# Will this change to a Trainium2 kernel pass its check?

The kernel runs 3 model parts in a row (starcoder3, gmlpb, pe) on the 8 cores of one Trainium2 chip. It is written with Tile and Bass and kept as a source tree under src/, which a build step joins into one file. The check builds it, runs it in the instruction-level simulator with the race detector on, and compares the outputs with a reference. The source before the change passes.

## The change

~~~diff
--- a/src/pe/mlp.py
+++ b/src/pe/mlp.py
@@ -8,9 +8,10 @@
         pe.wait(s.m["e", "w_up"], *(s.m["eh2", t] for t in range(TILES)))
         for k in range(8):
             last = pe.e.matmul(ps[:, :T], lhsT=s.ew["w_up"][:, k, m * 128 : (m + 1) * 128], rhs=s.eh2[:, k], start=k == 0, stop=k == 7)
+            if (m, k) in ((0, 7), (1, 3)):
+                steps = next(spread)
         blocks.append((b, ps[:, :T], pe.mark(last)))
-        if m < 2:
-            s.m["spread"] = next(spread)
+    s.m["spread"] = steps
     rstd, shift = s.espread[:, 0], s.espread[:, 1]
     dve.wait(*s.m["spread"], s.m["egw"])
     for m, (b, ps, done) in enumerate(blocks):
~~~

## Review

The change moves next(spread) from after the marks of blocks 0 and 1 into the matmul loop at (m, k) of (0, 7) and (1, 3). The question is what src/pe/mlp.py holds around this loop: where spread comes from, and where its steps run against the marks.

~~~text
$ cat -n src/pe/mlp.py | sed -n '1,70p'
1	from src.common.fold import window
2	from src.common.kit import ALU, ACT
3	from src.pe.config import PIECES, T, TILES
4	def up(s, ring, spread):
5	    pe, act, dve, blocks = s.pe, s.act, s.dve, []
6	    for m in range(4):
7	        b, ps = ring.take(pe)
8	        pe.wait(s.m["e", "w_up"], *(s.m["eh2", t] for t in range(TILES)))
9	        for k in range(8):
10	            last = pe.e.matmul(ps[:, :T], lhsT=s.ew["w_up"][:, k, m * 128 : (m + 1) * 128], rhs=s.eh2[:, k], start=k == 0, stop=k == 7)
11	        blocks.append((b, ps[:, :T], pe.mark(last)))
12	        if m < 2:
13	            s.m["spread"] = next(spread)
14	    rstd, shift = s.espread[:, 0], s.espread[:, 1]
15	    dve.wait(*s.m["spread"], s.m["egw"])
16	    for m, (b, ps, done) in enumerate(blocks):
17	        i, tmp = s.etmp.take(dve)
18	        dve.wait(done)
19	        for c in [slice(128 * t, 128 * t + 128) for t in range(TILES)] if m == 3 else [slice(0, T)]:
20	            x = dve.mark(dve.e.tensor_tensor(tmp[:, 0, c], ps[:, c], rstd[:, c], ALU.mult))
21	            dve.wait(x)
22	            last = dve.mark(dve.e.scalar_tensor_tensor(tmp[:, 1, c], shift[:, c], s.egw[:, m, 0:1], tmp[:, 0, c], ALU.mult, ALU.add))
23	            act.wait(last)
24	            mark = act.mark(act.e.activation(s.ehid[:, m, c], tmp[:, 1, c], ACT.Gelu_apprx_tanh, bias=s.egw[:, m, 1:2], scale=1.0))
25	            s.m["ehid", c.start // 128] = mark
26	        ring.give(b, x)
27	        s.etmp.give(i, mark)
28	def scale(s):
29	    dve = s.dve
30	    dve.wait(s.m["e", "w_down"], s.m["els_m"], s.m["eb_down"])
31	    for k in range(4):
32	        s.m["e", "w_down"] = dve.mark(dve.e.tensor_tensor(s.ew["w_down"][:, k], s.ew["w_down"][:, k], s.elm, ALU.mult))
33	    s.m["ebd"] = dve.mark(dve.e.tensor_tensor(s.ebd, s.ebd, s.elm[:48], ALU.mult))
34	def residual(s):
35	    x = s.ex2s.rearrange("p R f -> p (R f)")
36	    s.dve.wait(s.m["ex2s"], s.m["ebd"])
37	    s.m["ex2b"] = s.dve.mark(s.dve.e.tensor_tensor(x, x, s.ebd, ALU.add))
38	def down(s, ring):
39	    pe, marks = s.pe, []
40	    for j, c in enumerate(PIECES):
41	        for t in range(TILES):
42	            b, ps = ring.take(pe)
43	            ps = ps[:, : c.stop - c.start]
44	            pe.wait(s.m["e", "w_down"], s.m["ehid", t])
45	            for k in range(4):
46	                last = pe.e.matmul(ps, lhsT=s.ehid[:, k, t * 128 : (t + 1) * 128], rhs=s.ew["w_down"][:, k, c], start=k == 0, stop=k == 3)
47	            done = pe.mark(last)
48	            clock = s.dve if t % 2 else s.act
49	            clock.wait(done, *s.m["block1_over"])
50	            out = s.epart[:, t, c]
51	            mark = clock.mark(clock.e.copy(out, ps) if clock is s.act else clock.e.tensor_copy(out, ps))
52	            ring.give(b, mark)
53	            marks.append(mark)
54	        s.m["egot", j] = s.exchange.scatter(f"edn{j}", s.egot[:, :, c], s.epart[:, :, c], "R (S p) i f -> S (R p) i f", marks)
55	def seed(s, ring):
56	    s.m["y2"] = []
57	    for c in PIECES:
58	        b, ps = ring.take(s.pe)
59	        s.pe.wait(s.m["ex2b"], s.m["comb"])
60	        s.pe.e.matmul(ps[:48, : c.stop - c.start], lhsT=s.c["ident"][:48, :48], rhs=s.ex2s.rearrange("p R f -> p (R f)")[:, c], start=True, stop=False)
61	        s.m["y2"].append((b, ps[:48, : c.stop - c.start]))
62	def own(s, j, ring, clock):
63	    pe, js = s.pe, PIECES[j]
64	    b, ps = s.m["y2"][j]
65	    pe.wait(s.m["egot", j])
66	    for t in range(TILES):
67	        last = pe.e.matmul(ps, lhsT=window(s, t, 48), rhs=s.egot[:, t, js], start=False, stop=t == TILES - 1)
68	    clock.wait(pe.mark(last))
69	    mark = clock.mark(clock.e.copy(s.y2[:, js], ps) if clock is s.act else clock.e.tensor_copy(s.y2[:, js], ps))
70	    ring.give(b, mark)
~~~

The lines show that spread is an argument of up, that each next(spread) ran after pe.mark(last) at line 11, and that line 15 spreads its last value into dve.wait. They do not show what its steps emit. Where is the generator defined and passed in, and what touches espread?

~~~text
$ grep -rnE spread src
src/pe/mlp.py:4:def up(s, ring, spread):
src/pe/mlp.py:13:            s.m["spread"] = next(spread)
src/pe/mlp.py:14:    rstd, shift = s.espread[:, 0], s.espread[:, 1]
src/pe/mlp.py:15:    dve.wait(*s.m["spread"], s.m["egw"])
src/pe/order.py:76:    spread = out.statistics(s, [B(5), B(6)])
src/pe/order.py:80:    mlp.up(s, B(1, 2, 3, 4), spread)
src/pe/plan.py:20:    s.espread = under(f.at_ - f.first, "espread", [128, 2, T])
src/pe/out.py:57:    steps = norm.spread(s, vals, s.ehilo, s.erows, s.espread, rings)
src/common/norm.py:37:def spread(s, vals, hilo, rows, out, rings):
~~~

The grep shows the chain: src/pe/order.py line 76 makes spread from out.statistics, src/pe/out.py line 57 calls norm.spread, and src/common/norm.py line 37 defines it. What does each step of norm.spread issue, on which engines, and where does it yield?

~~~text
$ cat -n src/common/norm.py | sed -n '1,80p'
1	from src.common.kit import I32, ALU, AX, EPS
2	SEED, C0, C1 = float(0x5F1FFFF9), 1.68191391, 0.703952253
3	def root(s, v, y, ready):
4	    s.dve.wait(ready)
5	    s.pool.wait(s.dve.mark(s.dve.e.tensor_scalar(v, v, EPS, None, ALU.add)), s.m["half"])
6	    half = s.half[v.base_partition() : v.base_partition() + v.shape[0], : v.shape[1]]
7	    return s.pool.mark(s.pool.e.tensor_tensor(y, v, half, ALU.pow))
8	def rsqrt1(s, v, y, t, w):
9	    d = s.dve
10	    chain = lambda ins: d.wait(d.mark(ins))
11	    d.e.tensor_scalar(w[:, 0:1], v, -C1, -C1 * EPS, ALU.mult, ALU.add)
12	    d.e.tensor_scalar(w[:, 1:2], v, -0.5, -0.5 * EPS, ALU.mult, ALU.add)
13	    chain(d.e.tensor_scalar(v, v, EPS, None, ALU.add))
14	    chain(d.e.tensor_scalar(t.bitcast(I32), v.bitcast(I32), 1, None, ALU.logical_shift_right))
15	    chain(d.e.tensor_scalar(y.bitcast(I32), t.bitcast(I32), -1.0, SEED, ALU.mult, ALU.add))
16	    for i, c0 in enumerate((C0, 1.5)):
17	        chain(d.e.tensor_scalar(t, y, w[:, i : i + 1], y, ALU.mult, ALU.mult))
18	        chain(d.e.scalar_tensor_tensor(y, t, c0, y, ALU.add, ALU.mult))
19	def finish1(s, got, c, width, arrived):
20	    d = s.dve
21	    d.wait(arrived)
22	    chain = lambda ins: d.wait(d.mark(ins))
23	    chain(d.e.tensor_reduce(c[:, 0:2], got.rearrange("p R t -> p t R"), AX.X, ALU.add))
24	    chain(d.e.tensor_scalar(c[:, 0:2], c[:, 0:2], 1.0 / width, None, ALU.mult))
25	    chain(d.e.scalar_tensor_tensor(c[:, 2:3], c[:, 0:1], c[:, 0:1], c[:, 1:2], ALU.mult, ALU.subtract))
26	    chain(d.e.tensor_scalar(c[:, 2:3], c[:, 2:3], -1.0, 0.0, ALU.mult, ALU.max))
27	    rsqrt1(s, c[:, 2:3], c[:, 3:4], c[:, 4:5], c[:, 5:7])
28	def finish(s, got, tot, small, n, width, arrived):
29	    d = s.dve
30	    d.wait(arrived)
31	    d.wait(d.mark(d.e.tensor_reduce(tot, got.rearrange("p R i t -> p i t R"), AX.X, ALU.add)))
32	    d.wait(d.mark(d.e.tensor_scalar(tot, tot, 1.0 / width, None, ALU.mult)))
33	    var, y, t = (small[:, i, :n] for i in range(3))
34	    d.wait(d.mark(d.e.tensor_tensor(t, tot[:, :, 0], tot[:, :, 0], ALU.mult)))
35	    d.wait(d.mark(d.e.tensor_tensor(var, tot[:, :, 1], t, ALU.subtract)))
36	    d.wait(root(s, var, y, d.mark(d.e.tensor_scalar(var, var, 0.0, None, ALU.max))))
37	def spread(s, vals, hilo, rows, out, rings):
38	    dve, pe, act, tiles = s.dve, s.pe, s.act, vals.shape[1]
39	    dve.wait(dve.mark(dve.e.tensor_copy(hilo[:, :, :, 0], vals)))
40	    split = dve.mark(dve.e.tensor_tensor(hilo[:, :, :, 1], vals, hilo[:, :, :, 0], ALU.subtract))
41	    marks, n = [split, split], tiles * 128
42	    def evacuate(j, last, dst, src, b):
43	        clock = (dve, act)[j]
44	        clock.wait(pe.mark(last))
45	        marks[j] = clock.mark(clock.e.tensor_copy(dst, src) if clock is dve else clock.e.copy(dst, src))
46	        rings[j].give(b, marks[j])
47	    yield
48	    for j in range(2):
49	        b, ps = rings[j].take(pe)
50	        pe.wait(split)
51	        for t in range(tiles):
52	            last = pe.e.matmul(ps[:2, t * 128 : (t + 1) * 128], lhsT=hilo[:, t, j], rhs=s.c["ident"], start=True, stop=True)
53	        evacuate(j, last, rows[:, j], ps[:2, :n], b)
54	    yield
55	    for j in range(2):
56	        b, ps = rings[j].take(pe)
57	        pe.wait(marks[j])
58	        evacuate(j, pe.e.matmul(ps[:, :n], lhsT=s.c["ones"][:2, :], rhs=rows[:, j], start=True, stop=True), out[:, j], ps[:, :n], b)
59	    yield marks
~~~

The grep also named src/pe/out.py line 57 as the place that wraps norm.spread. What does out.statistics issue before it hands the steps on, and does it run the first of them?

~~~text
$ cat -n src/pe/out.py | sed -n '20,80p'
20	    act.wait(x2, s.m.get(("ex2", t - 1)))
21	    s.m["ex2", t] = act.mark(act.e.activation(s.ejunk, s.ex2[:, t], ACT.Square, accum_out=s.est[:, t, 1:2]))
22	def send_stats(s):
23	    s.m["est"] = s.exchange.gather("est", s.egot_st, s.est, "R p i t -> S p R i t", [s.m["ex2", t] for t in range(TILES)])
24	def send_residual(s):
25	    s.m["ex2s"] = s.exchange.scatter("ex2", s.ex2s, s.ex2, "R (S p) i f -> S (i p) R f", [s.m["ex2", t] for t in range(TILES)])
26	def send_x2(s, t, ring):
27	    pe, g, c = s.pe, s.vec_at[N + "g_m"], slice(128 * t, 128 * t + 128)
28	    b, ps = ring.take(pe)
29	    pe.wait(s.m["ex2", t])
30	    done = pe.mark(pe.e.transpose(half(ps)[:, :128], s.ex2[:, t], s.c["ident"]))
31	    s.dve.wait(done)
32	    gain = s.vec_cols[:, g : g + 8][:, s.ds(s.pid["dve"], 1)]
33	    mark = s.dve.mark(s.dve.e.tensor_scalar(s.ehown[:, c], half(ps)[:, :128], gain, None, ALU.mult))
34	    ring.give(b, mark)
35	    s.m["eh2", t] = s.exchange.gather(f"eh{t}", s.eh2[:, :, c], s.ehown[:, c], "R p t -> S p R t", [mark])
36	def weight_sums(s, ring):
37	    pe, dve, g = s.pe, s.dve, s.vec_at[N + "g_m"]
38	    both = s.vec_cols[:, g : g + 16].rearrange("p (v k) -> p k v", v=2)
39	    ready = dve.mark(dve.e.tensor_copy(s.egb, both))
40	    b, ps = ring.take(pe)
41	    pe.wait(ready, s.m["e", "w_up"])
42	    for m in range(4):
43	        for k in range(8):
44	            last = pe.e.matmul(ps[:, 2 * m : 2 * m + 2], lhsT=s.ew["w_up"][:, k, m * 128 : (m + 1) * 128], rhs=s.egb[:, k], start=k == 0, stop=k == 7)
45	    done = pe.mark(last)
46	    dve.wait(done)
47	    dve.wait(dve.mark(dve.e.tensor_copy(s.egw, ps[:, :8].rearrange("p (m v) -> p m v", m=4))))
48	    ring.give(b, (dve, dve.n))
49	    u = s.vec_at[N + "b_up"]
50	    s.m["egw"] = dve.mark(dve.e.tensor_tensor(s.egw[:, :, 1], s.egw[:, :, 1], s.vec_cols[:, u : u + 4], ALU.add))
51	def statistics(s, rings):
52	    dve = s.dve
53	    norm.finish(s, s.egot_st, s.etot, s.esmall, TILES, D, s.m["est"])
54	    mean, rstd, vals = s.etot[:, :, 0], s.esmall[:, 1], s.evals
55	    dve.e.tensor_copy(vals[:, :, 0], rstd)
56	    dve.wait(dve.mark(dve.e.scalar_tensor_tensor(vals[:, :, 1], mean, -1.0, rstd, ALU.mult, ALU.mult)))
57	    steps = norm.spread(s, vals, s.ehilo, s.erows, s.espread, rings)
58	    next(steps)
59	    return steps
~~~

The grep named src/pe/order.py lines 76 and 80, where spread is created and handed to mlp.up with B(1, 2, 3, 4); line 76 passes B(5) and B(6). What stands on the engines before and after mlp.up?

~~~text
$ cat -n src/pe/order.py | sed -n '40,110p'
40	        if u < 6:
41	            attend.scores(s, u, sr)
42	            attend.start(s, u, sr)
43	            if u:
44	                fill(s, 3)
45	            else:
46	                own(2, B(1), s.act)
47	                down.send_rows(s, 2)
48	        if 1 <= u < 7:
49	            attend.finish(s, u - 1)
50	        if u == 1:
51	            qkv.turn_v(s, small)
52	        if u in (4, 6, 8):
53	            attend.product(s, u // 2 - 2, mr)
54	            attend.send(s, u // 2 - 2)
55	        if u > 5:
56	            fill(s, (2, 4, 2)[u - 6])
57	        if 2 <= u < 8:
58	            attend.turn(s, u - 2, tr)
59	    s.preload(ACT.Gelu_apprx_tanh)
60	    own_ring, out_ring, x_ring = B(0, 1), B(2, 3), B(4)
61	    fill(s, 5)
62	    down.settle(s)
63	    down.send(s, 4)
64	    out.weight_sums(s, B(4))
65	    enter.add_bias(s)
66	    for t in range(3):
67	        out.tile(s, t, out_ring)
68	        fill(s, 4)
69	        if t < 2:
70	            out.send_x2(s, t, x_ring)
71	    out.send_stats(s)
72	    out.send_x2(s, 2, x_ring)
73	    mlp.scale(s)
74	    own(3, own_ring, s.act)
75	    fill(s, 99)
76	    spread = out.statistics(s, [B(5), B(6)])
77	    down.settle(s)
78	    down.send_rows(s, 3, [s.m["eh2", 2]])
79	    down.send(s, 5, after=s.m["eh2", 2])
80	    mlp.up(s, B(1, 2, 3, 4), spread)
81	    out.send_residual(s)
82	    mlp.residual(s)
83	    own(4, own_ring, s.act)
84	    down.send_rows(s, 4)
85	    mlp.down(s, B(4, 5, 6, 7))
86	    y2_ring = B(2, 3, 4)
87	    mlp.seed(s, y2_ring)
88	    own(5, own_ring)
89	    down.send_rows(s, 5)
90	    for j, clock in enumerate((s.act, s.dve, s.act)):
91	        warm.keep(s, 2, 6)
92	        mlp.own(s, j, y2_ring, clock)
~~~

Line 11 of src/pe/mlp.py calls pe.mark on a matmul that the change may separate from its mark by other instructions. Where in src/ are mark, wait, take and give defined?

~~~text
$ grep -rnE 'def (mark|wait|take|give|B|window)\b|^class ' src
src/common/clock.py:1:class Count:
src/common/clock.py:10:class Clock(Count):
src/common/clock.py:14:    def wait(self, *marks):
src/common/clock.py:25:    def mark(self, ins):
src/common/clock.py:27:class Ring:
src/common/clock.py:30:    def take(self, clock):
src/common/clock.py:40:    def give(self, i, *marks):
src/common/arena.py:4:class Arena:
src/common/arena.py:21:class Region:
src/common/arena.py:24:    def take(self, name, shape, dtype=BF):
src/common/banks.py:2:class Banks:
src/common/banks.py:8:class BankRing:
src/common/banks.py:11:    def take(self, clock):
src/common/banks.py:18:    def give(self, i, *marks):
src/common/stream.py:3:class Stream:
src/common/state.py:6:class State:
src/common/fold.py:11:def window(s, i, rows):
src/common/exchange.py:5:class Exchange:
src/common/softmax.py:4:class Rings:
src/build.py:43:class Module:
~~~

src/common/norm.py lines 42 to 59 show that both steps after the first yield mark their own matmuls with pe.mark and let dve or act wait for that mark; in the diff the step at (0, 7) comes before the mark of block 0's last matmul. How do mark and wait in src/common/clock.py count, and when is the increment attached?

~~~text
$ cat -n src/common/clock.py | sed -n '1,60p'
1	class Count:
2	    def __init__(self, tc, name):
3	        self.name, self.sem, self.n = name, tc.alloc_semaphore(name), 0
4	    def add(self, ins, by=1):
5	        ins.then_inc(self.sem, by)
6	        return self.expect(by)
7	    def expect(self, by):
8	        self.n += by
9	        return (self, self.n)
10	class Clock(Count):
11	    def __init__(self, tc, engine, name):
12	        super().__init__(tc, name)
13	        self.e, self.seen = engine, {}
14	    def wait(self, *marks):
15	        for mark in marks:
16	            if mark is None:
17	                continue
18	            if isinstance(mark, list):
19	                self.wait(*mark)
20	                continue
21	            count, n = mark
22	            if self.seen.get(count.name, 0) < n:
23	                self.e.wait_ge(count.sem, n)
24	                self.seen[count.name] = n
25	    def mark(self, ins):
26	        return self.add(ins)
27	class Ring:
28	    def __init__(self, slots):
29	        self.slots, self.credit, self.n = slots, [[] for _ in slots], 0
30	    def take(self, clock):
31	        i, slot, marks = self.open()
32	        clock.wait(*marks)
33	        return i, slot
34	    def open(self):
35	        i = self.n % len(self.slots)
36	        self.n += 1
37	        marks, self.credit[i] = self.credit[i], None
38	        assert marks is not None, "the slot's last readers come later in the program"
39	        return i, self.slots[i], marks
40	    def give(self, i, *marks):
41	        self.credit[i] = [*(self.credit[i] or []), *marks]
~~~

src/common/clock.py lines 4 to 9 number a mark when mark is called, but the increment sits on the instruction. Hazards: (a) mark counts swapped around (0, 7), so dve and act may leave early; (b) a foreign matmul inside block 1's accumulation; (c) banks 5 and 6; (d) engine cycles. The grep named Banks and BankRing in src/common/banks.py lines 2 to 18 as the source of ring.take and ring.give. Which bank does take hand out, what wait does it place on the tensor engine, and what does give record?

~~~text
$ cat -n src/common/banks.py | sed -n '1,40p'
1	from src.common.kit import BF
2	class Banks:
3	    def __init__(self, arena):
4	        self.ap = [b[:, :] for b in arena.banks]
5	        self.credit = [[] for _ in self.ap]
6	    def ring(self, *ids):
7	        return BankRing(self, ids)
8	class BankRing:
9	    def __init__(self, banks, ids):
10	        self.banks, self.ids, self.n = banks, ids, 0
11	    def take(self, clock):
12	        i = self.ids[self.n % len(self.ids)]
13	        self.n += 1
14	        marks, self.banks.credit[i] = self.banks.credit[i], None
15	        assert marks is not None, "the bank's last reader comes later in the program"
16	        clock.wait(*marks)
17	        return i, self.banks.ap[i]
18	    def give(self, i, *marks):
19	        self.banks.credit[i] = [*(self.banks.credit[i] or []), *marks]
20	def half(bank):
21	    return bank.bitcast(BF)
~~~

src/common/banks.py lines 11 to 19 hand a bank out with waits on its last readers. For hazards (a) and (d), the marks of one engine share one Count. Where in src/ are the Clock objects built, and does any site other than Count.add increment them or clear them?

~~~text
$ grep -rnE 'Clock\(|then_inc|wait_ge|sem_clear|Count\(' src
src/common/clock.py:5:        ins.then_inc(self.sem, by)
src/common/clock.py:10:class Clock(Count):
src/common/clock.py:23:                self.e.wait_ge(count.sem, n)
src/common/stream.py:6:        self.lanes = [Count(tc, f"lane{i}") for i in range(RING)]
src/common/state.py:11:        self.pe = Clock(tc, nc.tensor, "pe")
src/common/state.py:12:        self.act = Clock(tc, nc.scalar, "act")
src/common/state.py:13:        self.dve = Clock(tc, nc.vector, "dve")
src/common/state.py:14:        self.pool = Clock(tc, nc.gpsimd, "pool")
src/common/state.py:15:        self.sp = Clock(tc, nc.sync, "sp")
src/common/vectors.py:14:    count = Count(s.tc, "vec_rows")
src/common/exchange.py:8:        self.lanes = [Count(tc, f"sent{i}") for i in range(LANES)]
src/common/exchange.py:16:        arrived = Count(self.tc, "x_" + name)
src/common/exchange.py:23:        arrived = Count(self.tc, "x_" + name)
src/common/exchange.py:41:        arrived = Count(self.tc, "x_" + name)
src/common/exchange.py:46:                self.pool.e.wait_ge(count.sem, n)
src/common/exchange.py:58:                self.pool.e.nop().then_inc(lane.sem, most - engines)
src/common/exchange.py:60:                self.pool.e.nop().then_inc(arrived.sem, total)
src/star/order.py:95:    raw = Count(s.tc, "tables_raw")
~~~

The grep shows src/common/state.py lines 11 to 15 building one Clock per engine. src/pe/order.py lines 40 to 92 were read, but they call fill and own without defining them. For (c): where do fill and own come from?

~~~text
$ cat -n src/pe/order.py | sed -n '1,40p'
1	from src.common import consts, warm
2	from src.common.kit import ACT
3	from src.pe import attend, enter, mlp, out, plan, qkv
4	from src.star import down
5	from src.star.order import fill
6	def run(s):
7	    B = s.banks.ring
8	    own = lambda j, ring, clock=s.dve: down.own(s, j, range(5), ring, clock)
9	    consts.build_late(s)
10	    s.preload(ACT.Exp)
11	    qkv.tables(s, B(1, 2))
12	    own(1, s.down_ring)
13	    fill(s, 18)
14	    enter.own_columns(s, s.pid["pool"])
15	    down.settle(s)
16	    down.send(s, 2, after=s.m["all1", 0])
17	    down.load(s, 4, [s.m["all1", 0]])
18	    plan.load(s, ("w_o", "w_up"), ())
19	    plan.store_y1(s)
20	    down.load(s, 5)
21	    plan.load(s, ("w_down",), ())
22	    plan.load_scale(s, s.els, "ls_a", None)
23	    plan.load_scale(s, s.elm, "ls_m", None)
24	    plan.load_scale(s, s.ebd, "b_down", None)
25	    enter.normalise(s, [B(i) for i in (1, 2, 3, 4)])
26	    down.send_rows(s, 0)
27	    down.send_rows(s, 1)
28	    fill(s, 2)
29	    down.settle(s)
30	    down.send(s, 3)
31	    big, small = B(1, 2), B(3, 4)
32	    sr, tr, mr = B(0, 2), B(3, 4), B(1)
33	    k, q = qkv.block(s, "w_k", big), qkv.block(s, "w_q", big)
34	    qkv.evacuate(s, "w_k", k, big, small)
35	    v = qkv.block(s, "w_v", big)
36	    qkv.evacuate(s, "w_q", q, big, small)
37	    qkv.evacuate(s, "w_v", v, big, small)
38	    fill(s, 4)
39	    for u in range(9):
40	        if u < 6:
~~~

For (c) the filler's bank is still unread: src/pe/order.py line 5 imports fill from src/star/order.py. For which ring does the filler run, and where is down_ring set?

~~~text
$ grep -rnE 'down_ring|filler|s\.fill|B\(' src/star/order.py
19:    s.turn_ring, s.unsettled = B(5, 6, 7), None
25:    wide, A, D = B(4, 5, 6, 7, 0, 1, 2, 3), s.act, s.dve
43:    accs = [B(j).take(s.pe) for j in range(3)]
62:            qkv.send_kv(s, 0, *next(qkv.block(s, 0, None, B(3))), B(3))
69:        qkv.evacuate(s, 0, j, *accs[j], B(j))
71:    accs = B(0, 1)
72:    s.score_ring, s.flip_ring, s.mix_ring = B(2, 3, 4), B(5, 6), B(7)
115:    wo = B(0, 1)
131:    ring = B(2, 3, 4)
132:    s.down_ring = B(5, 6, 7)
164:                _whole(s, down.partial(s, 0, t, s.down_ring, (s.dve, s.act)[t % 2]))
170:    _whole(s, down.partial(s, 0, 3, s.down_ring, s.dve))
173:    pos.turn(s, 0, B(1, 2))
180:    down.own(s, 0, range(4), s.down_ring, s.act, lambda ps, mark: enter.stats_in(s, ps, mark))
188:        yield from up.block(s, 3, m, s.down_ring)
192:        yield from down.partial(s, j, t, s.down_ring, s.act)
~~~

For (c) src/star/order.py lines 132, 188 and 192 put the filler on down_ring with banks 5, 6 and 7, and its next takers lie behind credits. Its down.partial and the down.settle of src/pe/order.py line 77 are in src/star/down.py. Do they leave a bank of down_ring uncredited or its reader unmarked before norm.spread takes banks 5 and 6?

~~~text
$ cat -n src/star/down.py | sed -n '26,71p'
26	def partial(s, j, t, ring, clock):
27	    pe = s.pe
28	    c = next(i for i, (f, n) in enumerate(CHUNKS) if f <= t < f + n)
29	    b, ps = ring.take(pe)
30	    pe.wait(s.m["hid", c], s.m["wd", j])
31	    for k in range(6):
32	        if k:
33	            yield
34	        last = pe.e.matmul(ps, lhsT=s.hid[:, k, t * 128 : (t + 1) * 128], rhs=s.wd[j][:, k], start=k == 0, stop=k == 5)
35	    done = pe.mark(last)
36	    def empty():
37	        over = (s.m["attention_over"], s.m["part_sent", j - SLOTS] if j > SLOTS else None)
38	        clock.wait(done, *over)
39	        out = s.part[j][:, t]
40	        mark = clock.mark(clock.e.copy(out, ps) if clock is s.act else clock.e.tensor_copy(out, ps))
41	        ring.give(b, mark)
42	        s.m["partial", j, t] = mark
43	    s.unsettled = empty
44	    yield
45	def settle(s):
46	    empty, s.unsettled = s.unsettled, None
47	    if empty:
48	        empty()
49	def send(s, j, t0=0, n=TILES, after=None):
50	    marks = [s.m["partial", j, t] for t in range(t0, t0 + n)]
51	    if (j, t0) == (0, 0):
52	        marks.append(s.exchange.signal("free", [s.m["residual_sent"], *s.m["h_read"]]))
53	    tiles = slice(t0, t0 + n)
54	    mark = s.exchange.scatter(f"dn{j}_{t0}", s.got[j][:, tiles], s.part[j][:, tiles], "R (S p) i f -> S (R p) i f", [*marks, after])
55	    s.m.setdefault(("got", j), []).append(mark)
56	    s.m.setdefault(("part_sent", j), []).append(s.exchange.read)
57	def own(s, j, tiles, ring, clock, stats=None):
58	    js, first, rows = slice(j * 512, (j + 1) * 512), 16 * tiles[0], 16 * (tiles[-1] + 1)
59	    res = s.x2s.rearrange("p R f -> p (R f)")[:rows, js]
60	    b, ps, mark = fold(s, s.got[j], tiles, rows, s.m["got", j], ring, res if clock is s.act else None, s.m["x2s"])
61	    clock.wait(stats(ps, mark) if stats else mark, *s.m["part_sent", 0])
62	    out, src = s.y0[first:rows, js], ps[first:rows]
63	    if clock is s.act:
64	        ins = clock.e.copy(out, src)
65	    else:
66	        clock.wait(s.m["x2s"])
67	        ins = clock.e.tensor_tensor(out, src, res[first:], ALU.add)
68	    done = clock.mark(ins)
69	    ring.give(b, done)
70	    s.m["folded", j, tiles[0]] = mark
71	    s.m["y0", j] = [*s.m.get(("y0", j), []), done]
~~~

src/star/down.py lines 35 to 47 show that a bank is credited after its evacuation, and src/pe/order.py line 77 settles before mlp.up at line 80, so (c) is closed. Hazard (a) fires on the lines of clock.py, norm.py and mlp.py: after (0, 7) the marks are numbered in another order than the matmuls issue. What does the check report on the changed kernel?

## Verdict

1. The change runs next(spread) before pe.mark(last) of block 0, and the second step inside block 1 after k = 3.
2. Before, block 0's matmul was marked first, so numbers followed tensor-engine order.
3. clock.py lines 4 to 9: mark raises n when called, while the increment sits on the given instruction. Let N be the pe count before block 0's mark. norm.py lines 48 to 53 now take N+1 for the j = 0 matmuls and N+2 for j = 1; mlp.py line 11 then gives N+3 to matmul (0, 7), issued ahead of both.
4. At run time (0, 7) raises the count to N+1 and j = 0 to N+2. dve, waiting for N+1 (norm.py line 44), may copy j = 0's PSUM rows while pe writes them; act, waiting for N+2, likewise reads j = 1's bank. Nothing else orders these pairs. This weighs most: a data race.
5. Block 0's own reader waits for N+3, later than needed: safe. The increments all come from pe in order, so a semaphore race is unlikely.
6. The step in block 1 is marked before (1, 7) issues and is numbered in order; its matmuls use banks 5 and 6, while the blocks of mlp.up use B(1, 2, 3, 4). It waits for dve and act copies queued before line 15: no cycle.
7. Bank credits: order.py line 77 settles before line 80.

Forecast: data race.

## The check

~~~text
tile_stack_starcoder3_gmlpb_pe.py: 40 modules, 1908 lines
E   concourse.bass_interp.WorkerRaceCondition: Worker process crashed during simulation: 2 (exit code 1), 3 (exit code 1), 4 (exit code 1), 5 (exit code 1), 6 (exit code 1), 7 (exit code 1), 8 (exit code 1)
E   Worker 2 raised bass_rust.PsumBankConflict: PSUM bank conflict (core 1): DVE READ(bank5) and the earlier Activation READ(bank5) both use PSUM bank 5, partitions 0-31, and nothing orders them: the earlier instruction is Activation instruction #193 and engine DVE is only synchronized with Activation instructions through #191. Two engines may not access one 2048-byte PSUM bank within the same 32-partition quadrant at the same time, reads included and whether or not their bytes overlap (here partitions 0-127 on Activation and 0-1 on DVE): the bank is one single-ported RAM per partition and the hardware does not arbitrate. On trn2 the NEFF runs to completion and NRT reports TRAINIUM_NC_ERROR_TYPE_PSUM_COLLISION (NRT_EXEC_COMPLETED_WITH_ERR, code 1004), a colliding read can return corrupted data and a colliding Activation or DVE write is mostly dropped; measured for every pairing of a PE write, an Activation read or write and a DVE read or write in one block, clean across quadrants and across banks. Order the two with a semaphore wait, or put them on different banks. (neuron-cc's sched
E   Prior Instruction I-21435 : ACT TensorCopy wait:S[pe]>=218 out=[dt.bfloat16@timed_kernel/part5_206_set+1024:[[2560, 128], [1, 512]]] in=[dt.float32@bank5_set:[[512, 128], [1, 512]]]  update:S[act]++1 layer=timed_kernel
E   Current Instruction I-24253 : DVE TensorCopy wait:S[pe]>=221 out=[dt.bfloat16@timed_kernel/erows_254_set:[[768, 2], [1, 384]]] in=[dt.float32@bank5_set:[[512, 2], [1, 384]]]  update:S[dve]++1 layer=timed_kernel
E   Prior READ AP: PhysicalAccessPattern(ap=[[512, 128], [1, 512]], offset=0, dtype=dt.float32, dynamic_ap_info=None, memref='bank5', memsetref='bank5_set', shape_register=None, bass_ap=None)
E   Current READ AP: PhysicalAccessPattern(ap=[[512, 2], [1, 384]], offset=0, dtype=dt.float32, dynamic_ap_info=None, memref='bank5', memsetref='bank5_set', shape_register=None, bass_ap=None)
E   Prior Instruction Traceback:
E     File "test_sim_stack_starcoder3_gmlpb_pe.py", line 1161, in test_tile_stack_starcoder3_gmlpb_pe
E       _rtest()
E     File "test_sim_stack_starcoder3_gmlpb_pe.py", line 867, in test_tile_stack_starcoder3_gmlpb_pe
E       _ret = tile_stack_starcoder3_gmlpb_pe_kernel(tc, ins, outs)
E     File "src/main.py:16, in tile_stack_starcoder3_gmlpb_pe_kernel
E       schedule__run(tc, {k: whole(v) for k, v in ins.items()}, [whole(o) for o in outs])
E     File "src/schedule.py:25, in schedule__run
E       pe_order__run(s)
E     File "src/pe/order.py:75, in pe_order__run
E       star_order__fill(s, 99)
E     File "src/star/order.py:196, in star_order__fill
E       next(s.bulk, None)
E     File "src/star/order.py:191, in star_order___bulk
E       star_down__settle(s)
E     File "src/star/down.py:48, in star_down__settle
E       empty()
E     File "src/star/down.py:40, in empty
E       mark = clock.mark(clock.e.copy(out, ps) if clock is s.act else clock.e.tensor_copy(out, ps))
E   Current Instruction Traceback:
E     File "test_sim_stack_starcoder3_gmlpb_pe.py", line 1161, in test_tile_stack_starcoder3_gmlpb_pe
E       _rtest()
E     File "test_sim_stack_starcoder3_gmlpb_pe.py", line 867, in test_tile_stack_starcoder3_gmlpb_pe
E       _ret = tile_stack_starcoder3_gmlpb_pe_kernel(tc, ins, outs)
E     File "src/main.py:16, in tile_stack_starcoder3_gmlpb_pe_kernel
E       schedule__run(tc, {k: whole(v) for k, v in ins.items()}, [whole(o) for o in outs])
E     File "src/schedule.py:25, in schedule__run
E       pe_order__run(s)
E     File "src/pe/order.py:80, in pe_order__run
E       pe_mlp__up(s, B(1, 2, 3, 4), spread)
E     File "src/pe/mlp.py:12, in pe_mlp__up
E       steps = next(spread)
E     File "src/common/norm.py:53, in common_norm__spread
E       evacuate(j, last, rows[:, j], ps[:2, :n], b)
E     File "src/common/norm.py:45, in evacuate
E       marks[j] = clock.mark(clock.e.tensor_copy(dst, src) if clock is dve else clock.e.copy(dst, src))
E   (The other workers' errors are in this exception's `raised`, and on stderr.)
1 failed
~~~

## Finding the cause

The check reports PsumBankConflict on bank5, with a dve TensorCopy from norm.py line 45 waiting for pe at 221, and an earlier act copy as the other access. What do lines 4 to 16 of the changed src/pe/mlp.py now read, so that the mark can be placed before the step?

~~~text
$ cat -n src/pe/mlp.py | sed -n '1,20p'
1	from src.common.fold import window
2	from src.common.kit import ALU, ACT
3	from src.pe.config import PIECES, T, TILES
4	def up(s, ring, spread):
5	    pe, act, dve, blocks = s.pe, s.act, s.dve, []
6	    for m in range(4):
7	        b, ps = ring.take(pe)
8	        pe.wait(s.m["e", "w_up"], *(s.m["eh2", t] for t in range(TILES)))
9	        for k in range(8):
10	            last = pe.e.matmul(ps[:, :T], lhsT=s.ew["w_up"][:, k, m * 128 : (m + 1) * 128], rhs=s.eh2[:, k], start=k == 0, stop=k == 7)
11	            if (m, k) in ((0, 7), (1, 3)):
12	                steps = next(spread)
13	        blocks.append((b, ps[:, :T], pe.mark(last)))
14	    s.m["spread"] = steps
15	    rstd, shift = s.espread[:, 0], s.espread[:, 1]
16	    dve.wait(*s.m["spread"], s.m["egw"])
17	    for m, (b, ps, done) in enumerate(blocks):
18	        i, tmp = s.etmp.take(dve)
19	        dve.wait(done)
20	        for c in [slice(128 * t, 128 * t + 128) for t in range(TILES)] if m == 3 else [slice(0, T)]:
~~~

Lines 11 to 13 show the step at line 12 ahead of pe.mark(last) at line 13, which for block 0 numbers the marks out of issue order. The patch marks at k = 7 before the step and leaves the step at (1, 3). Does the check then pass, or does a further hazard appear?

The message names PsumBankConflict: the dve read of bank5 into erows (norm.py line 45), waiting for pe at 221, is unordered with the earlier act read of bank5 (down.py line 40, pe at 218). The changed mlp.py line 12 runs the step at (0, 7) before line 13 marks that matmul. The step's first mark therefore takes 221, but matmul (0, 7), ahead of it on pe, carries an increment too and raises the count to 221 first. The dve copy is then not ordered behind the j = 0 matmuls; those matmuls come after pe's wait on bank 5's credit, the act copy, so dve also misses that act copy. The moved next(spread) at (0, 7) set this off; the (1, 3) step is numbered in issue order.

~~~diff
--- a/src/pe/mlp.py
+++ b/src/pe/mlp.py
@@ -8,9 +8,10 @@
         pe.wait(s.m["e", "w_up"], *(s.m["eh2", t] for t in range(TILES)))
         for k in range(8):
             last = pe.e.matmul(ps[:, :T], lhsT=s.ew["w_up"][:, k, m * 128 : (m + 1) * 128], rhs=s.eh2[:, k], start=k == 0, stop=k == 7)
+            if k == 7:
+                blocks.append((b, ps[:, :T], pe.mark(last)))
             if (m, k) in ((0, 7), (1, 3)):
                 steps = next(spread)
-        blocks.append((b, ps[:, :T], pe.mark(last)))
     s.m["spread"] = steps
     rstd, shift = s.espread[:, 0], s.espread[:, 1]
     dve.wait(*s.m["spread"], s.m["egw"])
~~~

The check likely passes: matmul (0, 7) takes count 221, the first step's matmuls take 222 and 223, and the second step still runs after k = 3 of block 1 with its marks ahead of that block's. dve and act then wait for their own matmuls.

~~~text
tile_stack_starcoder3_gmlpb_pe.py: 40 modules, 1909 lines
Relative error of output 0 in the simulator: 5.431e-03
Relative error of output 1 in the simulator: 8.131e-03
Relative error of output 2 in the simulator: 9.059e-03
1 passed
~~~

The fix was run again with one part left out at a time (lines of the changed kernel):
- src/pe/mlp.py:11: needed; without it: E   AssertionError: the bank's last reader comes later in the program
- src/pe/mlp.py:13: needed; without it: E   AssertionError: I-24246: 2 semaphore updates (pe, pe) on one instruction; bass accepts 1. The compiler would reject pe. Put pe on a later instruction.

## Why

In src/pe/mlp.py the change runs next(spread) after matmul (0, 7) but before pe.mark(last). Clock.mark in src/common/clock.py counts in call order, so the last j = 0 matmul of src/common/norm.py is marked 221, while matmul (0, 7), issued earlier, already raises pe to 221. The dve copy of bank5 into erows can then pass before those matmuls, and so before the act copy (src/star/down.py line 40) whose mark pe awaits in BankRing.take. The check reported this dve read against that act read as PsumBankConflict. The patch moved only the mark ahead of the step, and the check passed. In these runs, marking block 0's last matmul before the step's matmuls were marked held; marking it after them failed.

Read before the verdict: src/pe/mlp.py:1-70, src/common/norm.py:1-80, src/pe/out.py:20-80, src/pe/order.py:40-110, src/common/clock.py:1-60, src/common/banks.py:1-40, src/pe/order.py:1-40, src/star/down.py:26-71.
